# Will this change to a Trainium2 kernel pass its check?

The kernel runs 3 model parts in a row (unet, mamba780, pythia1b) on the 8 cores of one Trainium2 chip. It is written with Tile and Bass and kept as a source tree under src/, which a build step joins into one file. The check builds it, runs it in the instruction-level simulator with the race detector on, and compares the outputs with a reference. The source before the change passes.

## The change

~~~diff
--- a/src/common/exchange.py
+++ b/src/common/exchange.py
@@ -1,17 +1,12 @@
-PATTERN = "R p c -> S p R c"
 def grant(kit, which, bufs):
     kit.nc.gpsimd.remote_sem_update_broadcast(kit.s.credit[which], kit.s.gone, release=bufs)
+def broadcast(kit, lane, dst, src, pattern, **sizes):
+    kit.nc.gpsimd.remote_dma_broadcast_einops(dst, src, remote_sem=kit.s.recv[lane], local_sem=kit.s.sent, repeat=pattern, sizes=sizes or None)
 def send(kit, lane, dst, src):
-    kit.nc.gpsimd.remote_dma_broadcast_einops(dst, src, remote_sem=kit.s.recv[lane], local_sem=kit.s.sent, repeat=PATTERN)
-def gather(kit, pairs):
-    with kit.tc.collective(replica_groups=[list(range(8))], shared_outs=[d for d, _ in pairs], sems=1) as cc:
-        total = 0
-        for dst, src in pairs:
-            total += cc.remote_dma_broadcast_einops(dst, src, remote_sem=cc.sems[0], repeat=PATTERN)
-        cc.wait_inc(cc.sems[0], total, acquire=[d for d, _ in pairs])
+    broadcast(kit, lane, dst, src, "R p c -> S p R c")
 def send_rem(kit, lane, dst, src):
     for a in range(2):
-        kit.nc.gpsimd.remote_dma_broadcast_einops(
-            dst[:, 8 + a], src[16 * a : 16 * a + 16], remote_sem=kit.s.recv[lane], local_sem=kit.s.sent, repeat="R p c -> S (R p) c"
-        )
+        broadcast(kit, lane, dst[:, 8 + a], src[16 * a : 16 * a + 16], "R p c -> S (R p) c")
+def send_woven(kit, lane, dst, src):
+    broadcast(kit, lane, dst, src, "R (k t) c -> S (R k) t c", k=16)
 
--- a/src/common/kit.py
+++ b/src/common/kit.py
@@ -30,7 +30,7 @@
         self.m = arena.place(tc.nc, rows)
         self.ps = arena.banks(tc.nc)
         self.s = Sems(tc)
-        self.core = {"sync": tc.nc.sync.partition_id(), "gpsimd": tc.nc.gpsimd.partition_id()}
+        self.core = {}
     def psb(self, bank):
         return self.ps[bank].bitcast(arena.BF16)
 
--- a/src/mamba/config.py
+++ b/src/mamba/config.py
@@ -11,5 +11,5 @@
 }
 GA, GO, TV, TP = 0, 12, 15, 27
 ORDER = (2, 0, 1)
-PG, Z, DT, U, WO, END = 39, 45, 51, 57, 63, 64
+PG, Z, DT, U, WO, END = 33, 39, 45, 51, 57, 58
 
--- a/src/mamba/out.py
+++ b/src/mamba/out.py
@@ -3,7 +3,7 @@
 from src.common.arena import F32
 from src.mamba.config import COLS, EPS, WO
 from src.mamba.ssd import LANE
-GATHERED = {2: 32, 0: 32, 1: 176}
+GATHERED = {2: 32, 0: 32, 1: 144}
 ZLANE = {2: 5, 0: 6, 1: 7}
 def run(kit, n, b, bank):
     nc, m, s = kit.nc, kit.m, kit.s
--- a/src/pythia/config.py
+++ b/src/pythia/config.py
@@ -17,5 +17,5 @@
 }
 PARAMS = (("g_a", 16), ("b_a", 16), ("g_m", 16), ("b_m", 16), ("b_o", 16), ("b_down", 16), ("b_up", 8))
 GA, BA, GM, BM, BO, BD, BU = 0, 16, 32, 48, 64, 80, 96
-K, V, QKV, UP, OUT, DOWN, END = 38, 64, 65, 68, 72, 73, 76
+K, V, QKV, UP, OUT, DOWN, END = 32, 58, 59, 62, 66, 67, 70
 
--- a/src/pythia/final.py
+++ b/src/pythia/final.py
@@ -10,7 +10,7 @@
     ps = kit.ps[5][:, 0:384].rearrange("p (c t) -> p c t", c=16)
     for lo, hi in ((0, 12), (12, 16)):
         pe.matmul(ps[:, lo:hi], m["identb"], m["xs"][:, lo % 12 : lo % 12 + hi - lo, FIRST:], start=lo == 0, stop=False)
-    pe.wait_ge(s.recv[0], 112)
+    pe.wait_ge(s.recv[0], 128)
     for r in range(8):
         mm = pe.matmul(kit.ps[5][:, 0:384], m["identb"], m["GP"][:, r], start=False, stop=r == 7)
     mm.then_inc(s.pe)
--- a/src/schedule.py
+++ b/src/schedule.py
@@ -16,10 +16,10 @@
     weights.convs(kit)
     weights.projections(kit)
     mamba_weights.params(kit)
-    stream.hold(kit, recv[2], 96)
+    stream.hold(kit, recv[2], 64)
     pythia_weights.cache(kit, "pK", K)
     pythia_weights.parameters(kit)
-    stream.hold(kit, recv[2], 144)
+    stream.hold(kit, recv[2], 112)
     mamba_weights.run(kit)
     stream.hold(kit, recv[5], 48)
     pythia_weights.cache(kit, "pV", V)
@@ -51,7 +51,7 @@
         at = pythia_weights.rest(kit, "pdA", at)
         pythia_weights.rest(kit, "pdC", at)
         n = pythia_block.run(kit, n)
-        for lane, count in ((6, 64), (5, 64), (7, 16), (0, 112)):
+        for lane, count in ((6, 64), (5, 64), (7, 16), (0, 128)):
             g.wait_ge(s.recv[lane], count)
         g.wait_ge(s.sent, n.sent)
         g.wait_ge(s.gone, 112)
--- a/src/unet/config.py
+++ b/src/unet/config.py
@@ -4,6 +4,7 @@
 G1, B1, G2, B2, G3, B3 = range(6)
 ROWS = (("b_c1c", "crow1", 0), ("time", "crow1", 1), ("b_c2c", "crow2", 0), ("b_o", "urow_o", 0))
 SHARDS = {
+    "unet_x": (None, SPEC),
     "unet_w_c1": (None, None, SPEC),
     "unet_w_c2": (None, None, SPEC),
     "unet_w_o": (None, SPEC),
@@ -13,5 +14,5 @@
 HEAD_PARAMS = ("b_q", "b_k", "b_v")
 BQ, BK, BV = range(3)
 SPLIT = (256, 254, 252)
-X, XO, C1, C2, WK, WQ, WV, WO, END = 0, 4, 5, 12, 19, 25, 31, 37, 38
+X, C1, C2, WK, WQ, WV, WO, END = 0, 1, 7, 13, 19, 25, 31, 32
 
--- a/src/unet/conv.py
+++ b/src/unet/conv.py
@@ -5,7 +5,7 @@
 BANKS = ((5, 6, 7, 0, 1), (2, 3, 4, 5, 6))
 IDLE = (2, 7)
 def taps(t):
-    return [8 * j + t if t < 8 else 3 * t + j for j in range(3)]
+    return [8 * j + t if t < 8 else 16 + 2 * j + t for j in range(3)]
 def bias(kit, out, row, cols, width, **flags):
     ones = kit.m["ones"][0 : row.shape[0], 0:1].to_broadcast([row.shape[0], width])
     return kit.nc.tensor.matmul(out, row[:, cols], ones, **flags)
@@ -50,7 +50,7 @@
     banks = [kit.ps[i] for i in BANKS[rnd - 1]]
     p0, p1, rem = banks[0][:, 0:cut], banks[2][:, 0 : 512 - cut], banks[3][0:32]
     pe.wait_ge(s.par[1], 112)
-    for i in range(7):
+    for i in range(6):
         pe.wait_ge(s.ring[(load + i) % 8], 16 * ((load + i) // 8 + 1))
     part(kit, w, row, p0, 0, cut, range(10), residual, n.act - 8).then_inc(s.pe)
     rest(kit, w, banks[1], n.act - 4)
@@ -71,29 +71,27 @@
     at = groupnorm.moments(kit, n._replace(dve=n.dve + 5), 1, 1).dve
     g.wait_ge(s.credit[0], 16 * rnd)
     g.wait_ge(s.dve, n.dve + 1)
-    exchange.send(kit, 0, m["G"][:, 0:8, 0:cut], m["hs"][:, 0:cut])
+    share.main(kit, rnd, 0)
     g.wait_ge(s.dve, n.dve + 4)
-    exchange.send_rem(kit, 0, m["G"][:, :, 0:cut], m["hr"][:, 0:cut])
-    exchange.send_rem(kit, 1, m["G"][:, :, cut:512], m["hr"][:, cut:512])
+    share.rem(kit, rnd, 0)
+    share.rem(kit, rnd, 1)
     a.wait_ge(s.sent, n.sent)
     a.wait_ge(s.pe, n.pe + 4)
     a.copy(m["hs"][:, cut:512], p1).then_inc(s.act)
     g.wait_ge(s.act, n.act + 1)
-    exchange.send(kit, 1, m["G"][:, 0:8, cut:512], m["hs"][:, cut:512])
+    share.main(kit, rnd, 1)
     v.wait_ge(s.act, n.act + 1)
     v.bn_stats(m["bn"][:, 0, 6:12], m["hs"][:, cut:512]).then_inc(s.dve)
-    n = groupnorm.moments(kit, n._replace(pe=n.pe + 4, act=n.act + 1, dve=at + 1, sent=n.sent + 96), 0, 2)
+    n = groupnorm.moments(kit, n._replace(pe=n.pe + 4, act=n.act + 1, dve=at + 1), 0, 2)
     gain, shift = ((G2, B2), (G3, B3))[rnd - 1]
     n = groupnorm.affine(kit, n, m["pc"][:, gain], m["pc"][:, shift], m["aff"][:, rnd], banks[4], EPS, IDLE[rnd - 1])
     pe_warm.warm(kit, IDLE[rnd - 1], 14)
     g.wait_ge(s.dve, n.dve)
     share.affine(kit, rnd)
-    return n._replace(sent=n.sent + 48)
-def gathered(kit):
-    return lambda t: kit.m["G"][:, t]
+    return n._replace(sent=n.sent + (144 if rnd == 2 else 96))
 def first(kit, n):
     n = run(kit, n, 1, "c1", C1, False)
-    n = share.normalize(kit, n, 1, gathered(kit))
+    n = share.normalize(kit, n, 1)
     n = share.silu(kit, n, 1)
     kit.nc.gpsimd.wait_ge(kit.s.dve, n.dve)
     exchange.grant(kit, 0, [kit.m["G"]])
@@ -106,5 +104,5 @@
     nc.scalar.wait_ge(s.dve, n.dve)
     for dst, ps in ((m["x2"][:, 0:cut], banks[0][:, 0:cut]), (m["x2"][:, cut:512], banks[2][:, 0 : 512 - cut]), (m["x2r"], banks[3][0:32])):
         nc.scalar.copy(dst, ps).then_inc(s.act)
-    return share.normalize(kit, n._replace(act=n.act + 3), 2, gathered(kit))
+    return share.normalize(kit, n._replace(act=n.act + 3), 2)
 
--- a/src/unet/intake.py
+++ b/src/unet/intake.py
@@ -2,47 +2,34 @@
 from src.common import consts, exchange, groupnorm, params
 from src.common import pe as pe_warm
 from src.unet import share
-from src.unet.config import B1, EPS, G1, HEAD_PARAMS, PARAMS, X, XO
+from src.unet.config import B1, EPS, G1, HEAD_PARAMS, PARAMS, X
 def own(kit, n):
     nc, m, s = kit.nc, kit.m, kit.s
-    v = nc.vector
+    v, a, g = nc.vector, nc.scalar, nc.gpsimd
     main, rem = kit.psb(5)[:, 0:512], kit.psb(6)[0:32, 0:512]
     for ap in (m["mv"], m["hp"][:, :, 1:2], m["hp"][:, :, 514:515]):
         v.memset(ap, 0.0).then_inc(s.dve)
     nc.tensor.wait_ge(s.pool, consts.IDENT)
-    nc.tensor.wait_ge(s.ring[XO], 16)
-    for lo, hi, ps in ((128, 160, rem), (0, 128, main)):
+    nc.tensor.wait_ge(s.ring[X], 16)
+    for lo, hi, ps in ((0, 128, main), (128, 160, rem)):
         for b in range(4):
             mm = nc.tensor.transpose(ps[:, 128 * b : 128 * b + 128], m["xo"][:, b, lo:hi], m["identb"])
         mm.then_inc(s.pe)
+    for group, dst, ps in ((1, m["hs"][:, 0:512], main), (2, m["hr"], rem)):
+        a.wait_ge(s.pe, n.pe + group)
+        a.copy(dst, ps).then_inc(s.act)
     v.wait_ge(s.dve, n.dve + 1)
-    v.wait_ge(s.pe, n.pe + 1)
-    v.bn_stats(m["bn"][0:32, 1, 0:6], rem).then_inc(s.dve)
-    v.wait_ge(s.pe, n.pe + 2)
-    v.bn_stats(m["bn"][:, 0, 0:6], main).then_inc(s.dve)
-    n = groupnorm.moments(kit, n._replace(pe=n.pe + 2, dve=n.dve + 5), 1, 1)
-    return groupnorm.moments(kit, n, 0, 1)
-def pick_rem(kit, n):
-    g, m, s = kit.nc.gpsimd, kit.m, kit.s
-    for i in range(4):
-        g.wait_ge(s.ring[X + i], 16)
-    for a in range(2):
-        cols = m["xn"].rearrange("p b (r k) -> p b r k", k=160)[:, :, :, 128 + 16 * a : 144 + 16 * a]
-        g.tensor_copy(m["xr"][:, a].rearrange("p b (r k) -> p b r k", k=16), cols).then_inc(s.pool)
-    return n._replace(pool=n.pool + 2)
-def spot(kit, t):
-    return kit.psb(t // 2)[:, 512 * (t % 2) : 512 * (t % 2) + 512]
-def turn(kit, n, tiles, rem):
-    nc, m, s = kit.nc, kit.m, kit.s
-    for t in tiles:
-        nc.tensor.wait_ge(s.ring[X + min(t // 2, 3)], 16)
-        if t == 8:
-            nc.tensor.wait_ge(s.pool, rem)
-        for b in range(4):
-            x = m["xn"][:, b, 160 * t : 160 * t + 128] if t < 8 else m["xr"][:, t - 8, b]
-            mm = nc.tensor.transpose(spot(kit, t)[:, 128 * b : 128 * b + 128], x, m["identb"])
-    mm.then_inc(s.pe)
-    return n._replace(pe=n.pe + 1)
+    v.wait_ge(s.act, n.act + 1)
+    v.bn_stats(m["bn"][:, 0, 0:6], m["hs"][:, 0:512]).then_inc(s.dve)
+    v.wait_ge(s.act, n.act + 2)
+    v.bn_stats(m["bn"][0:32, 1, 0:6], m["hr"]).then_inc(s.dve)
+    for count, send in ((1, share.main), (2, share.rem)):
+        g.wait_ge(s.act, n.act + count)
+        for i in range(2):
+            send(kit, 0, i)
+    n = n._replace(pe=n.pe + 2, act=n.act + 2, dve=n.dve + 5, sent=n.sent + 64)
+    n = groupnorm.moments(kit, n, 0, 1)
+    return groupnorm.moments(kit, n, 1, 1)
 def parameters(kit, n):
     nc, m, s = kit.nc, kit.m, kit.s
     v, k = nc.vector, len(PARAMS)
@@ -71,20 +58,16 @@
 def run(kit, n):
     nc, m, s = kit.nc, kit.m, kit.s
     g = nc.gpsimd
-    n = pick_rem(kit, n)
-    rem = n.pool
     n = own(kit, n)
     n = parameters(kit, n)
-    n = turn(kit, n, range(2), rem)
     nc.tensor.wait_ge(s.pool, consts.GROUPS)
-    n = groupnorm.affine(kit, n, m["pc"][:, G1], m["pc"][:, B1], m["aff"][:, 0], kit.ps[7][:, 256:264], EPS, 6)
+    n = groupnorm.affine(kit, n, m["pc"][:, G1], m["pc"][:, B1], m["aff"][:, 0], kit.ps[7][:, 256:264], EPS, 1)
     g.wait_ge(s.dve, n.dve)
     share.affine(kit, 0)
-    n = turn(kit, n._replace(sent=n.sent + 48), range(2, 10), rem)
-    n = head_parameters(kit, n)
-    pe_warm.warm(kit, 6, 12)
-    nc.vector.wait_ge(s.pe, n.pe)
-    n = share.normalize(kit, n, 0, lambda t: spot(kit, t))
+    kit.core["gpsimd"] = g.partition_id()
+    n = head_parameters(kit, n._replace(sent=n.sent + 32))
+    pe_warm.warm(kit, 1, 14)
+    n = share.normalize(kit, n, 0)
     n = share.silu(kit, n, 0)
     g.wait_ge(s.dve, n.dve)
     exchange.grant(kit, 0, [m["G"]])
--- a/src/unet/output.py
+++ b/src/unet/output.py
@@ -6,7 +6,7 @@
     nc, m, s = kit.nc, kit.m, kit.s
     pe, w = nc.tensor, m["wo"]
     mine, other = kit.ps[0], kit.ps[3][0:32]
-    pe.wait_ge(s.recv[2], 160)
+    pe.wait_ge(s.recv[2], 128)
     pe.wait_ge(s.recv[3], 16)
     pe.wait_ge(s.ring[WO % 8], 16 * (WO // 8 + 1))
     for t in range(8):
--- a/src/unet/plan.py
+++ b/src/unet/plan.py
@@ -4,19 +4,17 @@
 ROWS = [
     ("c1", 0, (128, 30, 160), BF16, U_IN, U_C1),
     ("c2", 9600, (128, 30, 160), BF16, U_IN, U_C2),
-    ("G", 19200, (128, 10, 512), BF16, U_C1, U_QKV),
+    ("G", 19200, (128, 10, 512), BF16, U_IN, U_QKV),
     ("wq", 30720, (128, 10, 256), BF16, U_IN, U_QKV),
     ("wk", 35840, (128, 10, 256), BF16, U_IN, U_QKV),
     ("wv", 40960, (128, 10, 256), BF16, U_IN, U_QKV),
     ("wo", 46080, (128, 10, 160), BF16, U_IN, U_O),
     ("xo", 49280, (128, 4, 160), BF16, U_IN, U_C2),
     ("hp", D, (128, 10, 516), BF16, U_IN, U_QKV),
-    ("xn", D + 10336, (128, 4, 1280), BF16, U_IN, U_IN),
     ("Gm", D + 10336, (128, 8, 640), BF16, U_QKV, U_O),
     ("hs", 29440, (128, 640), BF16, U_IN, U_O),
     ("hr", D + 21824, (32, 512), BF16, U_IN, U_O),
     ("hx", D + 22848, (128, 10, 128), BF16, U_QKV, U_QKV),
-    ("xr", E + 864, (128, 2, 4, 128), BF16, U_IN, U_IN),
     ("x2", E + 864, (128, 512), F32, U_C2, U_O),
     ("x2r", E + 2912, (32, 512), F32, U_C2, U_O),
     ("rp", E + 4960, (128, 512), F32, U_C1, U_O),
--- a/src/unet/share.py
+++ b/src/unet/share.py
@@ -1,24 +1,37 @@
 from src.common import exchange
 from src.common.kit import ACT, ALU
 from src.unet.config import SPLIT
+COUNT = (32, 64, 112)
 CHUNKS = (0, 2, 4, 7, 10)
 def parts(rnd):
     return (0, SPLIT[rnd]), (SPLIT[rnd], 512)
 def chunk(t):
     return 1 + (t >= 2) + (t >= 4) + (t >= 7)
+def send_main(kit, rnd, lane, dst, src):
+    (exchange.send_woven if rnd < 2 else exchange.send)(kit, lane, dst[:, 0:8], src)
+def send_rem(kit, rnd, lane, dst, src):
+    if rnd < 2:
+        exchange.send_woven(kit, lane, dst[:, 8:10], src)
+    else:
+        exchange.send_rem(kit, lane, dst, src)
 def affine(kit, rnd):
     aff, dst = kit.m["aff"][:, rnd], kit.m["AF"][:, rnd]
-    exchange.send(kit, 2, dst[:, 0:8], aff[:, 0])
-    exchange.send_rem(kit, 2, dst, aff[0:32, 1])
-def normalize(kit, n, rnd, source):
+    send_main(kit, rnd, 2, dst, aff[:, 0])
+    send_rem(kit, rnd, 2, dst, aff[0:32, 1])
+def main(kit, rnd, i):
+    lo, hi = parts(rnd)[i]
+    send_main(kit, rnd, i, kit.m["G"][:, :, lo:hi], kit.m["hs"][:, lo:hi])
+def rem(kit, rnd, i):
+    lo, hi = parts(rnd)[i]
+    send_rem(kit, rnd, i, kit.m["G"][:, :, lo:hi], kit.m["hr"][:, lo:hi])
+def normalize(kit, n, rnd):
     v, m, s = kit.nc.vector, kit.m, kit.s
     af = m["AF"][:, rnd]
-    v.wait_ge(s.recv[2], 48 * (rnd + 1))
+    v.wait_ge(s.recv[2], COUNT[rnd])
     for i, (lo, hi) in enumerate(parts(rnd)):
-        if rnd:
-            v.wait_ge(s.recv[i], 48 * rnd)
+        v.wait_ge(s.recv[i], COUNT[rnd])
         for t in range(10):
-            v.tensor_scalar(m["hp"][:, t, 2 + lo : 2 + hi], source(t)[:, lo:hi], af[:, t, 0:1], af[:, t, 1:2], ALU.mult, ALU.add).then_inc(s.dve)
+            v.tensor_scalar(m["hp"][:, t, 2 + lo : 2 + hi], m["G"][:, t, lo:hi], af[:, t, 0:1], af[:, t, 1:2], ALU.mult, ALU.add).then_inc(s.dve)
     return n._replace(dve=n.dve + 20)
 def silu(kit, n, rnd):
     a, m, s = kit.nc.scalar, kit.m, kit.s
--- a/src/unet/weights.py
+++ b/src/unet/weights.py
@@ -1,42 +1,38 @@
 from concourse import bass
 from src.common import stream
-from src.unet.config import C1, C2, HEAD_PARAMS, PARAMS, ROWS, WK, X, XO
-def by_tiles(dst, src, taps=1):
-    yield dst[:, 0 : 8 * taps], src.rearrange("(t x) c -> x t c", x=160)[0:128]
-    rows = src.rearrange("(j r x) c -> j r x c", j=taps, x=160)
-    for a in range(2):
-        for j in range(taps):
-            yield dst[:, (8 + a) * taps + j], rows[j][:, 128 + 16 * a : 144 + 16 * a]
+from src.unet.config import C1, C2, HEAD_PARAMS, PARAMS, ROWS, WK, X
 def begin(kit):
     nc, m, ins, q = kit.nc, kit.m, kit.ins, kit.nc.scalar
-    x = ins["unet_x"].rearrange("(b p) c -> p b c", p=128)
+    stream.issue(kit, X, [(m["xo"], ins["unet_x"].rearrange("(b p) c -> p b c", p=128))])
     row = lambda name: ins["unet_" + name] if len(ins["unet_" + name].shape) == 2 else ins["unet_" + name].unsqueeze(0)
-    loads = [(m["xn"][:, :, 320 * i : 320 * i + 320], x[:, :, 320 * i : 320 * i + 320]) for i in range(4)]
-    at = stream.issue(kit, X, loads[:2], q)
     for i, name in enumerate(PARAMS):
         q.dma_start(out=m["urow"][i : i + 1], in_=row(name)).then_inc(kit.s.par[0], 16)
-    stream.issue(kit, at, loads[2:], q)
-    stream.issue(kit, XO, [(m["xo"], x[:, :, bass.ds(kit.core["sync"] * 160, 160)])])
     for name, dst, i in ROWS:
-        nc.sync.dma_start(out=m[dst][i : i + 1], in_=row(name)).then_inc(kit.s.par[1], 16)
+        q.dma_start(out=m[dst][i : i + 1], in_=row(name)).then_inc(kit.s.par[1], 16)
     for i, name in enumerate(HEAD_PARAMS):
         vec = ins["unet_" + name].rearrange("(t k) -> t k", k=128)
-        nc.sync.dma_start(out=m["hrow"][10 * i : 10 * i + 10], in_=vec).then_inc(kit.s.par[1], 16)
-    stream.hold(kit, kit.s.ring[X + 2], 16)
+        q.dma_start(out=m["hrow"][10 * i : 10 * i + 10], in_=vec).then_inc(kit.s.par[1], 16)
 def conv(kit, name, at):
-    src = kit.ins["unet_w_" + name].rearrange("j k c -> (j k) c")
-    return stream.issue(kit, at, by_tiles(kit.m[name], src, 3))
-def heads(kit, name, at):
-    core, dst, src = kit.core["sync"], kit.m["w" + name], kit.ins["unet_w_" + name]
-    loads = []
-    for lo, col in ((0, core * 128), (128, core // 4 * 128 + 1024)):
-        loads += by_tiles(dst[:, :, lo : lo + 128], src[:, bass.ds(col, 128)])
-    return stream.issue(kit, at, loads)
+    dst, loads = kit.m[name], []
+    for j in range(3):
+        rows = kit.ins["unet_w_" + name][j].rearrange("(r x) c -> r x c", x=160)
+        loads.append((dst[:, 8 * j : 8 * j + 8], rows[:, 0:128].rearrange("r (k t) c -> r k (t c)", t=8)))
+        loads.append((dst[:, 24 + 2 * j : 26 + 2 * j], rows[:, 128:160].rearrange("r (k t) c -> r k (t c)", t=2)))
+    return stream.issue(kit, at, [(d.rearrange("p t c -> p (t c)"), s) for d, s in loads])
 def convs(kit):
     begin(kit)
     conv(kit, "c1", C1)
     conv(kit, "c2", C2)
+def heads(kit, name, at):
+    core, loads = kit.core["sync"], []
+    for lo, col in ((0, core * 128), (128, core // 4 * 128 + 1024)):
+        dst = kit.m["w" + name][:, :, lo : lo + 128]
+        rows = kit.ins["unet_w_" + name][:, bass.ds(col, 128)].rearrange("(r x) c -> r x c", x=160)
+        loads.append((dst[:, 0:8], rows[:, 0:128].rearrange("r x c -> x r c")))
+        loads += [(dst[:, 8 + a], rows[:, 128 + 16 * a : 144 + 16 * a]) for a in range(2)]
+    return stream.issue(kit, at, loads)
 def projections(kit):
+    kit.core["sync"] = kit.nc.sync.partition_id()
     at = WK
     for name in "kqv":
         at = heads(kit, name, at)
~~~

## Review

The diff moves the unet input to a sharded load and sends it between cores, so memory, ring slots and counts all shift. In what order does src/schedule.py place the loads, the blocks and the final waits, and which lane counts does it hold on?

~~~text
$ cat -n src/schedule.py | sed -n '1,63p'
1	from src.common import consts, exchange, pe, stream
2	from src.common.kit import N
3	from src.mamba import block, handover, out, prenorm
4	from src.mamba import plan as mamba_plan
5	from src.mamba import weights as mamba_weights
6	from src.pythia import block as pythia_block
7	from src.pythia import cache, norm
8	from src.pythia import plan as pythia_plan
9	from src.pythia import weights as pythia_weights
10	from src.pythia.config import END, K, OUT, V
11	from src.unet import attn, conv, intake, output, weights
12	from src.unet import plan as unet_plan
13	ROWS = [*consts.ROWS, *unet_plan.ROWS, *mamba_plan.ROWS, *pythia_plan.ROWS]
14	def early_loads(kit):
15	    recv = kit.s.recv
16	    weights.convs(kit)
17	    weights.projections(kit)
18	    mamba_weights.params(kit)
19	    stream.hold(kit, recv[2], 96)
20	    pythia_weights.cache(kit, "pK", K)
21	    pythia_weights.parameters(kit)
22	    stream.hold(kit, recv[2], 144)
23	    mamba_weights.run(kit)
24	    stream.hold(kit, recv[5], 48)
25	    pythia_weights.cache(kit, "pV", V)
26	    pythia_weights.first(kit)
27	def unet(kit, n):
28	    n = consts.build(kit, n)
29	    early_loads(kit)
30	    n = intake.run(kit, n)
31	    n = conv.first(kit, n)
32	    n = conv.second(kit, n)
33	    n = attn.run(kit, n)
34	    n = cache.turn(kit, n, range(3), (2, 6))
35	    n = output.run(kit, n)
36	    return cache.turn(kit, n, range(3, 6), (2, 6))
37	def run(kit):
38	    g, s = kit.nc.gpsimd, kit.s
39	    with kit.tc.tile_critical(name="all"):
40	        n = unet(kit, N())
41	        turned = n.pe
42	        n = norm.setup(kit, n, 4)
43	        n = prenorm.setup(kit, n)
44	        pe.warm(kit, 1, 20)
45	        stream.hold(kit, s.pe, turned)
46	        at = pythia_weights.rest(kit, "pwo", OUT)
47	        at = pythia_weights.rest(kit, "pdB", at)
48	        n = block.run(kit, n)
49	        exchange.grant(kit, 0, [kit.m["GP"]])
50	        stream.hold(kit, s.pe, n.pe)
51	        at = pythia_weights.rest(kit, "pdA", at)
52	        pythia_weights.rest(kit, "pdC", at)
53	        n = pythia_block.run(kit, n)
54	        for lane, count in ((6, 64), (5, 64), (7, 16), (0, 112)):
55	            g.wait_ge(s.recv[lane], count)
56	        g.wait_ge(s.sent, n.sent)
57	        g.wait_ge(s.gone, 112)
58	        for i in range(8):
59	            g.wait_ge(s.ring[i], 16 * ((END - 1 - i) // 8 + 1))
60	    handover.store(kit)
61	    for b in range(3):
62	        out.store(kit, b)
63	    kit.nc.sync.dma_start(out=kit.outs[2], in_=kit.m["orow"])
~~~

The schedule holds the sync stream on recv[2] and recv[5], and its tile_critical block ends with waits on recv, sent, gone and ring, before the stores. How does src/unet/intake.py order consts, loads and normalisation before the change?

~~~text
$ cat -n src/unet/intake.py | sed -n '1,80p'
1	from concourse import bass
2	from src.common import consts, exchange, groupnorm, params
3	from src.common import pe as pe_warm
4	from src.unet import share
5	from src.unet.config import B1, EPS, G1, HEAD_PARAMS, PARAMS, X, XO
6	def own(kit, n):
7	    nc, m, s = kit.nc, kit.m, kit.s
8	    v = nc.vector
9	    main, rem = kit.psb(5)[:, 0:512], kit.psb(6)[0:32, 0:512]
10	    for ap in (m["mv"], m["hp"][:, :, 1:2], m["hp"][:, :, 514:515]):
11	        v.memset(ap, 0.0).then_inc(s.dve)
12	    nc.tensor.wait_ge(s.pool, consts.IDENT)
13	    nc.tensor.wait_ge(s.ring[XO], 16)
14	    for lo, hi, ps in ((128, 160, rem), (0, 128, main)):
15	        for b in range(4):
16	            mm = nc.tensor.transpose(ps[:, 128 * b : 128 * b + 128], m["xo"][:, b, lo:hi], m["identb"])
17	        mm.then_inc(s.pe)
18	    v.wait_ge(s.dve, n.dve + 1)
19	    v.wait_ge(s.pe, n.pe + 1)
20	    v.bn_stats(m["bn"][0:32, 1, 0:6], rem).then_inc(s.dve)
21	    v.wait_ge(s.pe, n.pe + 2)
22	    v.bn_stats(m["bn"][:, 0, 0:6], main).then_inc(s.dve)
23	    n = groupnorm.moments(kit, n._replace(pe=n.pe + 2, dve=n.dve + 5), 1, 1)
24	    return groupnorm.moments(kit, n, 0, 1)
25	def pick_rem(kit, n):
26	    g, m, s = kit.nc.gpsimd, kit.m, kit.s
27	    for i in range(4):
28	        g.wait_ge(s.ring[X + i], 16)
29	    for a in range(2):
30	        cols = m["xn"].rearrange("p b (r k) -> p b r k", k=160)[:, :, :, 128 + 16 * a : 144 + 16 * a]
31	        g.tensor_copy(m["xr"][:, a].rearrange("p b (r k) -> p b r k", k=16), cols).then_inc(s.pool)
32	    return n._replace(pool=n.pool + 2)
33	def spot(kit, t):
34	    return kit.psb(t // 2)[:, 512 * (t % 2) : 512 * (t % 2) + 512]
35	def turn(kit, n, tiles, rem):
36	    nc, m, s = kit.nc, kit.m, kit.s
37	    for t in tiles:
38	        nc.tensor.wait_ge(s.ring[X + min(t // 2, 3)], 16)
39	        if t == 8:
40	            nc.tensor.wait_ge(s.pool, rem)
41	        for b in range(4):
42	            x = m["xn"][:, b, 160 * t : 160 * t + 128] if t < 8 else m["xr"][:, t - 8, b]
43	            mm = nc.tensor.transpose(spot(kit, t)[:, 128 * b : 128 * b + 128], x, m["identb"])
44	    mm.then_inc(s.pe)
45	    return n._replace(pe=n.pe + 1)
46	def parameters(kit, n):
47	    nc, m, s = kit.nc, kit.m, kit.s
48	    v, k = nc.vector, len(PARAMS)
49	    nc.tensor.wait_ge(s.par[0], 16 * k)
50	    params.turn(kit, m["urow"][:, 0:128], kit.psb(7)[:, 0:k])
51	    params.turn(kit, m["urow"][:, 128:160], kit.psb(7)[0:32, k : 2 * k]).then_inc(s.pe)
52	    v.memset(m["pc"], 0.0).then_inc(s.dve)
53	    v.wait_ge(s.dve, n.dve + 1)
54	    v.wait_ge(s.pe, n.pe + 1)
55	    v.tensor_copy(m["pc"][:, :, 0], kit.psb(7)[:, 0:k]).then_inc(s.dve)
56	    v.tensor_copy(m["pc"][0:32, :, 1], kit.psb(7)[0:32, k : 2 * k]).then_inc(s.dve)
57	    return n._replace(pe=n.pe + 1, dve=n.dve + 3)
58	def head_parameters(kit, n):
59	    nc, m, s = kit.nc, kit.m, kit.s
60	    g, core, k = nc.gpsimd, kit.core["gpsimd"], 10 * len(HEAD_PARAMS)
61	    nc.tensor.wait_ge(s.par[1], 112)
62	    nc.tensor.wait_ge(s.dve, n.dve)
63	    params.turn(kit, m["hrow"], kit.psb(7)[:, 0:k]).then_inc(s.pe)
64	    nc.vector.wait_ge(s.pe, n.pe + 1)
65	    nc.vector.tensor_copy(m["ph"], kit.psb(7)[:, 0:k]).then_inc(s.dve)
66	    g.wait_ge(s.dve, n.dve + 1)
67	    mine = m["ph"].rearrange("p (k t) -> p k t", t=10)
68	    g.tensor_copy(m["po"][:, :, 0:1], mine[:, :, bass.ds(core, 1)]).then_inc(s.pool)
69	    g.tensor_copy(m["po"][:, :, 1:2], mine[:, :, bass.ds(core // 4 + 8, 1)]).then_inc(s.pool)
70	    return n._replace(pe=n.pe + 1, dve=n.dve + 1, pool=n.pool + 2)
71	def run(kit, n):
72	    nc, m, s = kit.nc, kit.m, kit.s
73	    g = nc.gpsimd
74	    n = pick_rem(kit, n)
75	    rem = n.pool
76	    n = own(kit, n)
77	    n = parameters(kit, n)
78	    n = turn(kit, n, range(2), rem)
79	    nc.tensor.wait_ge(s.pool, consts.GROUPS)
80	    n = groupnorm.affine(kit, n, m["pc"][:, G1], m["pc"][:, B1], m["aff"][:, 0], kit.ps[7][:, 256:264], EPS, 6)
~~~

The schedule lists stream.hold without its body. How does src/common/stream.py number ring slots, and does it wait for a free slot before an issue?

~~~text
$ cat -n src/common/stream.py | sed -n '1,13p'
1	from src.common.kit import RING
2	def hold(kit, sem, value):
3	    kit.nc.sync.wait_ge(sem, value)
4	def issue(kit, first, loads, engine=None):
5	    q, ring = engine or kit.nc.sync, kit.s.ring
6	    loads = list(loads)
7	    for i, (dst, src) in enumerate(loads, first):
8	        if i >= RING:
9	            q.wait_ge(ring[i % RING], 16 * (i // RING))
10	        q.dma_start(out=dst, in_=src).then_inc(ring[i % RING], 16)
11	    return first + len(loads)
12	def rows(tensor):
13	    return tensor.rearrange("(t p) c -> p t c", p=128)
~~~

src/common/stream.py makes an issue wait for the previous use of its ring slot. In src/unet/conv.py, which engines write hs and hr in each round, and what do those writes wait for, now that the changed intake also sends from hs and hr?

~~~text
$ cat -n src/unet/conv.py | sed -n '1,80p'
1	from src.common import exchange, groupnorm
2	from src.common import pe as pe_warm
3	from src.unet import share
4	from src.unet.config import B2, B3, C1, C2, EPS, G2, G3
5	BANKS = ((5, 6, 7, 0, 1), (2, 3, 4, 5, 6))
6	IDLE = (2, 7)
7	def taps(t):
8	    return [8 * j + t if t < 8 else 3 * t + j for j in range(3)]
9	def bias(kit, out, row, cols, width, **flags):
10	    ones = kit.m["ones"][0 : row.shape[0], 0:1].to_broadcast([row.shape[0], width])
11	    return kit.nc.tensor.matmul(out, row[:, cols], ones, **flags)
12	def part(kit, w, row, ps, lo, hi, tiles, residual, silu=None):
13	    nc, m, s = kit.nc, kit.m, kit.s
14	    if tiles[0] == 0:
15	        if silu is not None:
16	            nc.tensor.wait_ge(s.act, silu + 1)
17	        bias(kit, ps, row, slice(0, 128), hi - lo, start=True, stop=False)
18	    for t in tiles:
19	        if silu is not None:
20	            nc.tensor.wait_ge(s.act, silu + share.chunk(t))
21	        for j, slot in enumerate(taps(t)):
22	            stop = t == 9 and j == 2 and not residual
23	            mm = nc.tensor.matmul(ps, w[:, slot, 0:128], m["hp"][:, t, 1 + lo + j : 1 + hi + j], start=False, stop=stop)
24	    if residual and tiles[-1] == 9:
25	        for b in range(lo // 128, (hi + 127) // 128):
26	            a, z = max(lo, 128 * b), min(hi, 128 * b + 128)
27	            mm = nc.tensor.matmul(ps[:, a - lo : z - lo], m["xo"][:, b, 0:128], m["identb"][:, a % 128 : a % 128 + z - a], start=False, stop=z == hi)
28	    return mm
29	def rest(kit, w, ps, silu):
30	    nc, m, s = kit.nc, kit.m, kit.s
31	    i = 0
32	    for t in range(10):
33	        nc.tensor.wait_ge(s.act, silu + share.chunk(t))
34	        for j, slot in enumerate(taps(t)):
35	            g = slice(32 * (i % 4), 32 * (i % 4) + 32)
36	            mm = nc.tensor.matmul(ps[g], w[:, slot, 128:160], m["hp"][:, t, 1 + j : 513 + j], start=i < 4, stop=i >= 26)
37	            i += 1
38	    mm.then_inc(s.pe)
39	def total(kit, row, out, residual):
40	    nc, m, s = kit.nc, kit.m, kit.s
41	    nc.tensor.matmul(out, m["sel4"], m["rp"], start=True, stop=False)
42	    for b in range(4 if residual else 0):
43	        nc.tensor.matmul(out[:, 128 * b : 128 * b + 128], m["xo"][:, b, 128:160], m["identb"], start=False, stop=False)
44	    bias(kit, out, row, slice(128, 160), 512, start=False, stop=True).then_inc(s.pe)
45	def run(kit, n, rnd, name, load, residual):
46	    nc, m, s = kit.nc, kit.m, kit.s
47	    v, pe, a, g = nc.vector, nc.tensor, nc.scalar, nc.gpsimd
48	    w, row = m[name], m[name.replace("c", "crow")]
49	    (_, cut), _ = share.parts(rnd)
50	    banks = [kit.ps[i] for i in BANKS[rnd - 1]]
51	    p0, p1, rem = banks[0][:, 0:cut], banks[2][:, 0 : 512 - cut], banks[3][0:32]
52	    pe.wait_ge(s.par[1], 112)
53	    for i in range(7):
54	        pe.wait_ge(s.ring[(load + i) % 8], 16 * ((load + i) // 8 + 1))
55	    part(kit, w, row, p0, 0, cut, range(10), residual, n.act - 8).then_inc(s.pe)
56	    rest(kit, w, banks[1], n.act - 4)
57	    part(kit, w, row, p1, cut, 512, range(4), residual)
58	    pe.wait_ge(s.dve, n.dve + 3)
59	    total(kit, row, rem, residual)
60	    part(kit, w, row, p1, cut, 512, range(4, 10), residual).then_inc(s.pe)
61	    pe_warm.warm(kit, IDLE[rnd - 1], 4)
62	    v.wait_ge(s.sent, n.sent)
63	    v.wait_ge(s.pe, n.pe + 1)
64	    v.tensor_copy(m["hs"][:, 0:cut], p0).then_inc(s.dve)
65	    v.bn_stats(m["bn"][:, 0, 0:6], p0).then_inc(s.dve)
66	    v.wait_ge(s.pe, n.pe + 2)
67	    v.tensor_copy(m["rp"], banks[1]).then_inc(s.dve)
68	    v.wait_ge(s.pe, n.pe + 3)
69	    v.tensor_copy(m["hr"], rem).then_inc(s.dve)
70	    v.bn_stats(m["bn"][0:32, 1, 0:6], rem).then_inc(s.dve)
71	    at = groupnorm.moments(kit, n._replace(dve=n.dve + 5), 1, 1).dve
72	    g.wait_ge(s.credit[0], 16 * rnd)
73	    g.wait_ge(s.dve, n.dve + 1)
74	    exchange.send(kit, 0, m["G"][:, 0:8, 0:cut], m["hs"][:, 0:cut])
75	    g.wait_ge(s.dve, n.dve + 4)
76	    exchange.send_rem(kit, 0, m["G"][:, :, 0:cut], m["hr"][:, 0:cut])
77	    exchange.send_rem(kit, 1, m["G"][:, :, cut:512], m["hr"][:, cut:512])
78	    a.wait_ge(s.sent, n.sent)
79	    a.wait_ge(s.pe, n.pe + 4)
80	    a.copy(m["hs"][:, cut:512], p1).then_inc(s.act)
~~~

The diff gives G a lifetime from U_IN on and drops xn and xr. Which byte ranges and lifetimes does src/unet/plan.py list, and which rows could share bytes with G, hs or hr in U_IN?

~~~text
$ cat -n src/unet/plan.py | sed -n '1,43p'
1	from src.common.arena import BF16, F32, U_AT, U_C1, U_C2, U_IN, U_O, U_QKV
2	D = 168064
3	E = D + 24576
4	ROWS = [
5	    ("c1", 0, (128, 30, 160), BF16, U_IN, U_C1),
6	    ("c2", 9600, (128, 30, 160), BF16, U_IN, U_C2),
7	    ("G", 19200, (128, 10, 512), BF16, U_C1, U_QKV),
8	    ("wq", 30720, (128, 10, 256), BF16, U_IN, U_QKV),
9	    ("wk", 35840, (128, 10, 256), BF16, U_IN, U_QKV),
10	    ("wv", 40960, (128, 10, 256), BF16, U_IN, U_QKV),
11	    ("wo", 46080, (128, 10, 160), BF16, U_IN, U_O),
12	    ("xo", 49280, (128, 4, 160), BF16, U_IN, U_C2),
13	    ("hp", D, (128, 10, 516), BF16, U_IN, U_QKV),
14	    ("xn", D + 10336, (128, 4, 1280), BF16, U_IN, U_IN),
15	    ("Gm", D + 10336, (128, 8, 640), BF16, U_QKV, U_O),
16	    ("hs", 29440, (128, 640), BF16, U_IN, U_O),
17	    ("hr", D + 21824, (32, 512), BF16, U_IN, U_O),
18	    ("hx", D + 22848, (128, 10, 128), BF16, U_QKV, U_QKV),
19	    ("xr", E + 864, (128, 2, 4, 128), BF16, U_IN, U_IN),
20	    ("x2", E + 864, (128, 512), F32, U_C2, U_O),
21	    ("x2r", E + 2912, (32, 512), F32, U_C2, U_O),
22	    ("rp", E + 4960, (128, 512), F32, U_C1, U_O),
23	    ("urow", E + 7008, (6, 160), BF16, U_IN, U_IN),
24	    ("crow1", E + 7328, (2, 160), BF16, U_IN, U_C1),
25	    ("crow2", E + 7648, (1, 160), BF16, U_IN, U_C2),
26	    ("urow_o", E + 7968, (1, 160), BF16, U_IN, U_O),
27	    ("hrow", E + 8288, (30, 128), BF16, U_IN, U_IN),
28	    ("pc", E + 8544, (128, 6, 2), F32, U_IN, U_C2),
29	    ("ph", E + 8608, (128, 30), F32, U_IN, U_IN),
30	    ("po", E + 8736, (128, 3, 2), F32, U_IN, U_AT),
31	    ("bn", E + 8768, (128, 2, 12), F32, U_IN, U_C2),
32	    ("mv", E + 8864, (128, 2, 3), F32, U_IN, U_C2),
33	    ("gs", E + 8896, (4, 4), F32, U_IN, U_C2),
34	    ("aff", E + 8928, (128, 3, 2, 2), F32, U_IN, U_C2),
35	    ("AF", E + 8992, (128, 3, 10, 2), F32, U_IN, U_QKV),
36	    ("q", 0, (128, 640), BF16, U_QKV, U_AT),
37	    ("km", 1280, (128, 2, 512), BF16, U_QKV, U_AT),
38	    ("va", 3328, (128, 4, 256), BF16, U_QKV, U_AT),
39	    ("p", 5376, (128, 4, 512), BF16, U_AT, U_AT),
40	    ("pT", 9472, (128, 4, 512), BF16, U_AT, U_AT),
41	    ("mixn", 13568, (128, 5, 128), BF16, U_AT, U_O),
42	    ("smax", 14848, (128, 40), F32, U_AT, U_AT),
43	]
~~~

src/unet/conv.py lines 62 and 78 make the writers of hs and hr wait on n.sent, and line 72 waits for credit[0] before G is sent. The hazards are G overlap in U_IN, a missed recv, sent or credit count, pattern support, weight layout, ring slots, a late partition_id and a moved hold. Where does src/ use recv, credit, sent, gone, core, gather or PATTERN?

~~~text
$ grep -rnE 'recv\[|recv =|credit\[|\.sent|\.gone|kit\.core|gather\(|PATTERN|grant\(|exchange\.send' src
src/mamba/proj.py:186:    exchange.grant(kit, 1, [kit.m["Y2"], kit.m["Y0"], kit.m["Y1"]])
src/mamba/handover.py:9:        nc.tensor.wait_ge(s.recv[6], 48)
src/mamba/handover.py:29:    g.tensor_copy(m["xres"][:, b], m["y0n"][:, b, bass.ds(kit.core["gpsimd"] * COLS, COLS)]).then_inc(s.pool)
src/mamba/block.py:17:    exchange.grant(kit, 2, [m["Z2"], m["Z0"], m["Z1"]])
src/mamba/weights.py:13:    m, ins, core = kit.m, kit.ins, kit.core["sync"]
src/mamba/weights.py:26:    core, rows = kit.core["sync"], m["mrows"]
src/mamba/ssd.py:85:    g.wait_ge(s.credit[1], 32)
src/mamba/ssd.py:88:    exchange.send(kit, LANE[b], m[f"Y{b}"].bitcast(F32), ys[:, 0:386].bitcast(F32))
src/mamba/ssd.py:89:    return n._replace(pe=n.pe + 1, act=n.act + 1, dve=n.dve + 3, sent=n.sent + 16)
src/mamba/out.py:12:    v.wait_ge(s.recv[LANE[b]], GATHERED[b])
src/mamba/out.py:19:    pe.wait_ge(s.recv[LANE[b]], GATHERED[b])
src/mamba/out.py:30:    g.wait_ge(s.credit[2], 32)
src/mamba/out.py:32:    exchange.send(kit, ZLANE[b], m[f"Z{b}"], m["yo"][:, b])
src/mamba/out.py:33:    return n._replace(pe=n.pe + 1, dve=n.dve + 3, pool=n.pool + 1, sent=n.sent + 16)
src/mamba/prenorm.py:33:        engine.wait_ge(s.recv[5], 48)
src/mamba/prenorm.py:44:    v.wait_ge(s.sent, n.sent)
src/pythia/norm.py:22:        engine.wait_ge(s.recv[5], 64)
src/pythia/final.py:7:    g.wait_ge(s.credit[0], 48)
src/pythia/final.py:9:    exchange.send(kit, 0, m["GP"], m["part"].rearrange("p c t -> p (c t)"))
src/pythia/final.py:13:    pe.wait_ge(s.recv[0], 112)
src/pythia/final.py:28:    return n._replace(pe=n.pe + 3, act=n.act + 1, dve=n.dve + 2, sent=n.sent + 16)
src/schedule.py:15:    recv = kit.s.recv
src/schedule.py:19:    stream.hold(kit, recv[2], 96)
src/schedule.py:22:    stream.hold(kit, recv[2], 144)
src/schedule.py:24:    stream.hold(kit, recv[5], 48)
src/schedule.py:49:        exchange.grant(kit, 0, [kit.m["GP"]])
src/schedule.py:55:            g.wait_ge(s.recv[lane], count)
src/schedule.py:56:        g.wait_ge(s.sent, n.sent)
src/schedule.py:57:        g.wait_ge(s.gone, 112)
src/common/kit.py:20:        self.sent, self.gone = (tc.alloc_semaphore(n) for n in ("sent", "gone"))
src/common/kit.py:21:        self.recv = [tc.alloc_semaphore(f"recv{i}", fresh=True) for i in range(LANES)]
src/common/exchange.py:1:PATTERN = "R p c -> S p R c"
src/common/exchange.py:2:def grant(kit, which, bufs):
src/common/exchange.py:3:    kit.nc.gpsimd.remote_sem_update_broadcast(kit.s.credit[which], kit.s.gone, release=bufs)
src/common/exchange.py:5:    kit.nc.gpsimd.remote_dma_broadcast_einops(dst, src, remote_sem=kit.s.recv[lane], local_sem=kit.s.sent, repeat=PATTERN)
src/common/exchange.py:6:def gather(kit, pairs):
src/common/exchange.py:10:            total += cc.remote_dma_broadcast_einops(dst, src, remote_sem=cc.sems[0], repeat=PATTERN)
src/common/exchange.py:15:            dst[:, 8 + a], src[16 * a : 16 * a + 16], remote_sem=kit.s.recv[lane], local_sem=kit.s.sent, repeat="R p c -> S (R p) c"
src/unet/intake.py:60:    g, core, k = nc.gpsimd, kit.core["gpsimd"], 10 * len(HEAD_PARAMS)
src/unet/intake.py:83:    n = turn(kit, n._replace(sent=n.sent + 48), range(2, 10), rem)
(72 lines in all)
~~~

src/unet/plan.py put G at 19200 and hr at D + 21824. Which lifetimes does src/common/arena.py define, and does its place function check that live rows do not overlap or order them in time?

~~~text
$ cat -n src/common/arena.py | sed -n '1,53p'
1	from concourse import mybir
2	F32, BF16 = mybir.dt.float32, mybir.dt.bfloat16
3	BASE, TOTAL = 16512, 212800
4	SIZE = {F32: 4, BF16: 2}
5	(U_IN, U_C1, U_C2, U_QKV, U_AT, U_O, M_PRE, M_PROJ, M_SSD, M_OUT, P_LN, P_QKV, P_AT, P_FF, P_END) = range(15)
6	def nbytes(shape, dtype):
7	    n = SIZE[dtype]
8	    for d in shape[1:]:
9	        n *= d
10	    return -(-n // 32) * 32
11	def check(rows):
12	    for i, (name, off, shape, dtype, first, last) in enumerate(rows):
13	        end = off + nbytes(shape, dtype)
14	        assert off % 32 == 0 and end <= TOTAL, (name, off, end)
15	        for other, o, s, d, f, l in rows[:i]:
16	            apart = o >= end or off >= o + nbytes(s, d) or f > last or first > l
17	            assert apart and other != name, f"{name} meets {other}"
18	def place(nc, rows):
19	    check(rows)
20	    nc.alloc_sbuf_tensor("arena", [128, TOTAL], mybir.dt.uint8)
21	    return {n: nc.alloc_sbuf_tensor_at(n, list(s), d, offset=BASE + o)[:] for n, o, s, d, _, _ in rows}
22	def banks(nc):
23	    return [nc.alloc_psum_tensor(f"bank{i}", [128, 512], F32)[:] for i in range(8)]
~~~

The first part of the list left out src/unet after line 83 of intake. Which lines of src/unet use recv, credit, sent, core, gather or PATTERN in attn, conv and output?

~~~text
$ grep -rnE 'recv\[|credit\[|\.sent|kit\.core|gather\(|PATTERN|grant\(|exchange\.send|share\.|s\.pool' src/unet
src/unet/intake.py:12:    nc.tensor.wait_ge(s.pool, consts.IDENT)
src/unet/intake.py:31:        g.tensor_copy(m["xr"][:, a].rearrange("p b (r k) -> p b r k", k=16), cols).then_inc(s.pool)
src/unet/intake.py:40:            nc.tensor.wait_ge(s.pool, rem)
src/unet/intake.py:60:    g, core, k = nc.gpsimd, kit.core["gpsimd"], 10 * len(HEAD_PARAMS)
src/unet/intake.py:68:    g.tensor_copy(m["po"][:, :, 0:1], mine[:, :, bass.ds(core, 1)]).then_inc(s.pool)
src/unet/intake.py:69:    g.tensor_copy(m["po"][:, :, 1:2], mine[:, :, bass.ds(core // 4 + 8, 1)]).then_inc(s.pool)
src/unet/intake.py:79:    nc.tensor.wait_ge(s.pool, consts.GROUPS)
src/unet/intake.py:82:    share.affine(kit, 0)
src/unet/intake.py:83:    n = turn(kit, n._replace(sent=n.sent + 48), range(2, 10), rem)
src/unet/intake.py:87:    n = share.normalize(kit, n, 0, lambda t: spot(kit, t))
src/unet/intake.py:88:    n = share.silu(kit, n, 0)
src/unet/intake.py:90:    exchange.grant(kit, 0, [m["G"]])
src/unet/output.py:9:    pe.wait_ge(s.recv[2], 160)
src/unet/output.py:10:    pe.wait_ge(s.recv[3], 16)
src/unet/output.py:24:    pe.wait_ge(s.recv[4], 16)
src/unet/output.py:33:    v.wait_ge(s.sent, n.sent)
src/unet/output.py:41:    g.wait_ge(s.credit[2], 16)
src/unet/output.py:44:        exchange.send(kit, lane, m["G0"][:, 0:8, lo:hi], m["hs"][:, lo:hi])
src/unet/output.py:46:        exchange.send_rem(kit, lane, m["G0"][:, :, lo:hi], m["hr"][:, lo:hi])
src/unet/output.py:47:    return n._replace(pe=n.pe + 3, act=n.act + 1, dve=n.dve + 3, sent=n.sent + 96)
src/unet/attn.py:56:    pe.wait_ge(s.pool, n.pool + 2)
src/unet/attn.py:114:    a.wait_ge(s.sent, n.sent)
src/unet/attn.py:153:    g, block = nc.gpsimd, kit.core["gpsimd"] % 4
src/unet/attn.py:155:    exchange.grant(kit, 1, [m["Gm"]])
src/unet/attn.py:157:        g.tensor_copy(m["hx"][:, lo : lo + 5], m["hp"][:, lo : lo + 5, bass.ds(block * 128 + 2, 128)]).then_inc(s.pool)
src/unet/attn.py:159:    exchange.grant(kit, 2, [m["G0"]])
src/unet/attn.py:160:    g.wait_ge(s.credit[1], 16)
src/unet/attn.py:163:        exchange.send(kit, lane, m["Gm"][:, :, lo:hi], m["hs"][:, lo:hi])
src/unet/attn.py:170:    return N(n.pe + PE_END, n.act + ACT_END, n.dve + DVE_END, n.pool + 2, n.sent + 48)
src/unet/conv.py:20:            nc.tensor.wait_ge(s.act, silu + share.chunk(t))
src/unet/conv.py:33:        nc.tensor.wait_ge(s.act, silu + share.chunk(t))
src/unet/conv.py:49:    (_, cut), _ = share.parts(rnd)
src/unet/conv.py:62:    v.wait_ge(s.sent, n.sent)
src/unet/conv.py:72:    g.wait_ge(s.credit[0], 16 * rnd)
src/unet/conv.py:74:    exchange.send(kit, 0, m["G"][:, 0:8, 0:cut], m["hs"][:, 0:cut])
src/unet/conv.py:76:    exchange.send_rem(kit, 0, m["G"][:, :, 0:cut], m["hr"][:, 0:cut])
src/unet/conv.py:77:    exchange.send_rem(kit, 1, m["G"][:, :, cut:512], m["hr"][:, cut:512])
src/unet/conv.py:78:    a.wait_ge(s.sent, n.sent)
src/unet/conv.py:82:    exchange.send(kit, 1, m["G"][:, 0:8, cut:512], m["hs"][:, cut:512])
src/unet/conv.py:85:    n = groupnorm.moments(kit, n._replace(pe=n.pe + 4, act=n.act + 1, dve=at + 1, sent=n.sent + 96), 0, 2)
(53 lines in all)
~~~

The arena check in src/common/arena.py refuses rows that overlap in bytes and in lifetime. Which rows with a U_IN lifetime, and which origin constants such as S and V, do the plans and src/common/consts.py hold, so that G, now 19200 to 29440 from U_IN, can be compared with them?

~~~text
$ grep -rnE '(, U_IN,|, U_C1,|, U_C2,|^[A-Z, ]+ = [A-Z0-9+ ,]+$|LANE = |LANE=|, 0, P_END)' src
src/mamba/config.py:2:COLS = 192
src/mamba/config.py:12:GA, GO, TV, TP = 0, 12, 15, 27
src/mamba/config.py:14:PG, Z, DT, U, WO, END = 39, 45, 51, 57, 63, 64
src/mamba/plan.py:1:from src.common.arena import BF16, F32, M_OUT, M_PRE, M_PROJ, M_SSD, P_LN, U_AT, U_IN, U_O
src/mamba/plan.py:2:D = 168064
src/mamba/plan.py:3:S = 5120
src/mamba/plan.py:4:V = 69824
src/mamba/plan.py:6:    ("mz", 51200, (128, 12, 392), BF16, U_IN, M_PROJ),
src/mamba/plan.py:7:    ("mu", 60608, (128, 12, 384), BF16, U_IN, M_PROJ),
src/mamba/plan.py:8:    ("mpg", V, (128, 12, 256), BF16, U_IN, M_PROJ),
src/mamba/plan.py:9:    ("mwo", 76928, (128, 24, 192), BF16, U_IN, M_OUT),
src/mamba/plan.py:22:    ("mrows", 50560, (128, 128), BF16, U_IN, M_PRE),
src/mamba/plan.py:26:    ("dtb", 50816, (128, 6), BF16, U_IN, M_PROJ),
src/mamba/plan.py:27:    ("alog", 50848, (128, 6), BF16, U_IN, M_PROJ),
src/mamba/plan.py:28:    ("skp", 50880, (128, 6), BF16, U_IN, M_SSD),
src/mamba/ssd.py:6:LANE = {2: 3, 0: 4, 1: 2}
src/mamba/out.py:7:ZLANE = {2: 5, 0: 6, 1: 7}
src/pythia/config.py:2:TILES, TOK, FIRST, SEQS, PAST, FF = 16, 32, 8, 24, 128, 1024
src/pythia/config.py:19:GA, BA, GM, BM, BO, BD, BU = 0, 16, 32, 48, 64, 80, 96
src/pythia/config.py:20:K, V, QKV, UP, OUT, DOWN, END = 38, 64, 65, 68, 72, 73, 76
src/pythia/plan.py:1:from src.common.arena import BF16, F32, M_SSD, P_AT, P_END, P_FF, P_LN, P_QKV, U_IN, U_O
src/pythia/plan.py:2:C = 206848
src/pythia/plan.py:3:T = 40960
src/pythia/plan.py:5:    ("pK", 86144, (128, 24, 256), BF16, U_IN, U_O),
src/pythia/plan.py:6:    ("pV", 98432, (128, 24, 256), BF16, U_IN, P_AT),
src/pythia/plan.py:7:    ("pqkv", 110720, (128, 16, 768), BF16, U_IN, P_QKV),
src/pythia/plan.py:8:    ("pup", 135296, (128, 16, 1024), BF16, U_IN, P_FF),
src/pythia/plan.py:14:    ("prows", C, (128, 128), BF16, U_IN, P_LN),
src/pythia/plan.py:15:    ("brow", C + 256, (1, 768), BF16, U_IN, P_QKV),
src/pythia/plan.py:16:    ("cs", C + 1792, (128, 2, 32), BF16, U_IN, P_QKV),
src/common/kit.py:7:RING = 8
src/common/kit.py:8:LANES = 8
src/common/arena.py:3:BASE, TOTAL = 16512, 212800
src/common/arena.py:5:(U_IN, U_C1, U_C2, U_QKV, U_AT, U_O, M_PRE, M_PROJ, M_SSD, M_OUT, P_LN, P_QKV, P_AT, P_FF, P_END) = range(15)
src/common/consts.py:1:from src.common.arena import BF16, F32, P_END, U_C2, U_IN
src/common/consts.py:3:OFF = 203616
src/common/consts.py:5:    ("identf", OFF, (128, 128), F32, U_IN, P_END),
src/common/consts.py:6:    ("identb", OFF + 512, (128, 128), BF16, U_IN, P_END),
src/common/consts.py:7:    ("tri", OFF + 768, (128, 128), F32, U_IN, P_END),
src/common/consts.py:8:    ("fence", OFF + 1280, (128, 128), BF16, U_IN, P_END),
(81 lines in all)
~~~

src/unet/share.py is changed in normalize and affine. Which waits do normalize and silu in the old lines keep?

~~~text
$ cat -n src/unet/share.py | sed -n '1,30p'
1	from src.common import exchange
2	from src.common.kit import ACT, ALU
3	from src.unet.config import SPLIT
4	CHUNKS = (0, 2, 4, 7, 10)
5	def parts(rnd):
6	    return (0, SPLIT[rnd]), (SPLIT[rnd], 512)
7	def chunk(t):
8	    return 1 + (t >= 2) + (t >= 4) + (t >= 7)
9	def affine(kit, rnd):
10	    aff, dst = kit.m["aff"][:, rnd], kit.m["AF"][:, rnd]
11	    exchange.send(kit, 2, dst[:, 0:8], aff[:, 0])
12	    exchange.send_rem(kit, 2, dst, aff[0:32, 1])
13	def normalize(kit, n, rnd, source):
14	    v, m, s = kit.nc.vector, kit.m, kit.s
15	    af = m["AF"][:, rnd]
16	    v.wait_ge(s.recv[2], 48 * (rnd + 1))
17	    for i, (lo, hi) in enumerate(parts(rnd)):
18	        if rnd:
19	            v.wait_ge(s.recv[i], 48 * rnd)
20	        for t in range(10):
21	            v.tensor_scalar(m["hp"][:, t, 2 + lo : 2 + hi], source(t)[:, lo:hi], af[:, t, 0:1], af[:, t, 1:2], ALU.mult, ALU.add).then_inc(s.dve)
22	    return n._replace(dve=n.dve + 20)
23	def silu(kit, n, rnd):
24	    a, m, s = kit.nc.scalar, kit.m, kit.s
25	    for i, (lo, hi) in enumerate(parts(rnd)):
26	        for c in range(4):
27	            a.wait_ge(s.dve, n.dve - 20 + 10 * i + CHUNKS[c + 1])
28	            tiles = m["hp"][:, CHUNKS[c] : CHUNKS[c + 1], 2 + lo : 2 + hi]
29	            a.activation(tiles, tiles, ACT.Silu).then_inc(s.act)
30	    return n._replace(act=n.act + 8)
~~~

The full lines of src/unet/weights.py before the change were not printed. How do the old conv and heads functions there lay out rows per tile and pass dst shapes?

~~~text
$ cat -n src/unet/weights.py | sed -n '1,44p'
1	from concourse import bass
2	from src.common import stream
3	from src.unet.config import C1, C2, HEAD_PARAMS, PARAMS, ROWS, WK, X, XO
4	def by_tiles(dst, src, taps=1):
5	    yield dst[:, 0 : 8 * taps], src.rearrange("(t x) c -> x t c", x=160)[0:128]
6	    rows = src.rearrange("(j r x) c -> j r x c", j=taps, x=160)
7	    for a in range(2):
8	        for j in range(taps):
9	            yield dst[:, (8 + a) * taps + j], rows[j][:, 128 + 16 * a : 144 + 16 * a]
10	def begin(kit):
11	    nc, m, ins, q = kit.nc, kit.m, kit.ins, kit.nc.scalar
12	    x = ins["unet_x"].rearrange("(b p) c -> p b c", p=128)
13	    row = lambda name: ins["unet_" + name] if len(ins["unet_" + name].shape) == 2 else ins["unet_" + name].unsqueeze(0)
14	    loads = [(m["xn"][:, :, 320 * i : 320 * i + 320], x[:, :, 320 * i : 320 * i + 320]) for i in range(4)]
15	    at = stream.issue(kit, X, loads[:2], q)
16	    for i, name in enumerate(PARAMS):
17	        q.dma_start(out=m["urow"][i : i + 1], in_=row(name)).then_inc(kit.s.par[0], 16)
18	    stream.issue(kit, at, loads[2:], q)
19	    stream.issue(kit, XO, [(m["xo"], x[:, :, bass.ds(kit.core["sync"] * 160, 160)])])
20	    for name, dst, i in ROWS:
21	        nc.sync.dma_start(out=m[dst][i : i + 1], in_=row(name)).then_inc(kit.s.par[1], 16)
22	    for i, name in enumerate(HEAD_PARAMS):
23	        vec = ins["unet_" + name].rearrange("(t k) -> t k", k=128)
24	        nc.sync.dma_start(out=m["hrow"][10 * i : 10 * i + 10], in_=vec).then_inc(kit.s.par[1], 16)
25	    stream.hold(kit, kit.s.ring[X + 2], 16)
26	def conv(kit, name, at):
27	    src = kit.ins["unet_w_" + name].rearrange("j k c -> (j k) c")
28	    return stream.issue(kit, at, by_tiles(kit.m[name], src, 3))
29	def heads(kit, name, at):
30	    core, dst, src = kit.core["sync"], kit.m["w" + name], kit.ins["unet_w_" + name]
31	    loads = []
32	    for lo, col in ((0, core * 128), (128, core // 4 * 128 + 1024)):
33	        loads += by_tiles(dst[:, :, lo : lo + 128], src[:, bass.ds(col, 128)])
34	    return stream.issue(kit, at, loads)
35	def convs(kit):
36	    begin(kit)
37	    conv(kit, "c1", C1)
38	    conv(kit, "c2", C2)
39	def projections(kit):
40	    at = WK
41	    for name in "kqv":
42	        at = heads(kit, name, at)
43	    src = kit.ins["unet_w_o"].rearrange("(t p) c -> p t c", p=128)
44	    return stream.issue(kit, at, [(kit.m["wo"], src)])
~~~

src/unet/weights.py showed slots 8j+t and 3t+j before, and its rem loads already use shapes of unequal rank. Pattern encoding, partition_id placement and unet_x in SHARDS are open. Does the check of the changed kernel confirm that the counts, layouts and lifetimes agree?

## Verdict

1. Change: each core loads its 160 columns of unet_x, transposes them, and broadcasts hs and hr into G; rounds 0 and 1 use a woven channel layout.
2. G memory: 19200 to 29440 lies between c2 (ends 9600 + 9600) and hs (29440); the U_IN rows printed lie elsewhere, and arena.py asserts that rows sharing a lifetime do not overlap. The first G send has no credit, but no local writer of G appeared; round 1 waits for credit[0] 16 (conv.py line 72), granted after normalize.
3. hs and hr reuse: conv.py lines 62 and 78 wait on sent, now 64 + 32 = 96; later rounds add 96 and 144.
4. Counts: recv[2] and lanes 0 and 1 reach 32, 64, 112; then output 128, mamba 144, GP 128 agree.
5. Ring: 1 + 6 + 6 + 18 + 1 = 32 loads; K, PG and V shift by 6 alike.
6. Layout: partition 16r+k, tile t holds channel 160r+8k+t (rem 160r+128+2k+t) in G, AF and conv weights; taps give 8j+t and 24+2j+t-8. Round 2 keeps the old layout for the heads.
7. PSUM: bank 5 and 6 reads by scalar precede silu, on which conv waits; bank 1 is idle in intake.
8. Greatest risk, open: whether the encoder accepts the woven pattern with 8-byte runs; likely accepted. Likewise partition_id inside tile_critical and unet_x in SHARDS are likely accepted.

Forecast: passes.

## The check

~~~text
tile_stack_unet_mamba780_pythia1b.py: 36 modules, 1778 lines
Relative error of output 0 in the simulator: 3.719e-03
Relative error of output 1 in the simulator: 5.310e-03
Relative error of output 2 in the simulator: 6.129e-03
1 passed
~~~

## What the pass rests on

The check printed 1 passed, so encoding, partition_id and sharding hold here. Reading G in round 0 now depends on arrivals from the other cores. Which lines of the changed src/unet/share.py make normalize wait for those arrivals?

~~~text
$ cat -n src/unet/share.py | sed -n '1,43p'
1	from src.common import exchange
2	from src.common.kit import ACT, ALU
3	from src.unet.config import SPLIT
4	COUNT = (32, 64, 112)
5	CHUNKS = (0, 2, 4, 7, 10)
6	def parts(rnd):
7	    return (0, SPLIT[rnd]), (SPLIT[rnd], 512)
8	def chunk(t):
9	    return 1 + (t >= 2) + (t >= 4) + (t >= 7)
10	def send_main(kit, rnd, lane, dst, src):
11	    (exchange.send_woven if rnd < 2 else exchange.send)(kit, lane, dst[:, 0:8], src)
12	def send_rem(kit, rnd, lane, dst, src):
13	    if rnd < 2:
14	        exchange.send_woven(kit, lane, dst[:, 8:10], src)
15	    else:
16	        exchange.send_rem(kit, lane, dst, src)
17	def affine(kit, rnd):
18	    aff, dst = kit.m["aff"][:, rnd], kit.m["AF"][:, rnd]
19	    send_main(kit, rnd, 2, dst, aff[:, 0])
20	    send_rem(kit, rnd, 2, dst, aff[0:32, 1])
21	def main(kit, rnd, i):
22	    lo, hi = parts(rnd)[i]
23	    send_main(kit, rnd, i, kit.m["G"][:, :, lo:hi], kit.m["hs"][:, lo:hi])
24	def rem(kit, rnd, i):
25	    lo, hi = parts(rnd)[i]
26	    send_rem(kit, rnd, i, kit.m["G"][:, :, lo:hi], kit.m["hr"][:, lo:hi])
27	def normalize(kit, n, rnd):
28	    v, m, s = kit.nc.vector, kit.m, kit.s
29	    af = m["AF"][:, rnd]
30	    v.wait_ge(s.recv[2], COUNT[rnd])
31	    for i, (lo, hi) in enumerate(parts(rnd)):
32	        v.wait_ge(s.recv[i], COUNT[rnd])
33	        for t in range(10):
34	            v.tensor_scalar(m["hp"][:, t, 2 + lo : 2 + hi], m["G"][:, t, lo:hi], af[:, t, 0:1], af[:, t, 1:2], ALU.mult, ALU.add).then_inc(s.dve)
35	    return n._replace(dve=n.dve + 20)
36	def silu(kit, n, rnd):
37	    a, m, s = kit.nc.scalar, kit.m, kit.s
38	    for i, (lo, hi) in enumerate(parts(rnd)):
39	        for c in range(4):
40	            a.wait_ge(s.dve, n.dve - 20 + 10 * i + CHUNKS[c + 1])
41	            tiles = m["hp"][:, CHUNKS[c] : CHUNKS[c + 1], 2 + lo : 2 + hi]
42	            a.activation(tiles, tiles, ACT.Silu).then_inc(s.act)
43	    return n._replace(act=n.act + 8)
~~~

The wait in normalize is the first candidate to leave out, if the detector does not count the later affine send as ordering the earlier G sends. Where does lib/concourse name RaceCondition?

~~~text
$ grep -rnE 'RaceCondition|SemaphoreRace|vector clock|happens.before|race detector' lib/concourse
(library or docs, not printed)
~~~

src/unet/share.py line 32 holds the arrival wait of normalize. The grep pointed to lib/concourse/race_detector.pyi. What do lines 90 to 165 there say about the completion of a remote transfer?

~~~text
$ cat -n lib/concourse/race_detector.pyi | sed -n '90,165p'
(library or docs, not printed)
~~~

The stub has a method prove_dma_ring_prefix; whether such a proof lets the affine arrivals cover the earlier G sends is open. Which lines of lib/concourse/bass_interp.py call that proof?

~~~text
$ grep -rnE 'prove_dma_ring_prefix|ring_prefix|proves_earlier_writes|ring_pos' lib/concourse/bass_interp.py
(nothing)
~~~

That list is empty, so it does not tell whether remote rings are covered by the proof. A second candidate is the gpsimd wait on the act counter before the sends in the changed intake. Which lines of src/unet/intake.py hold that wait?

~~~text
$ grep -rnE 'g\.wait_ge|share\.|send\(|a\.copy|a\.wait_ge' src/unet/intake.py
19:        a.wait_ge(s.pe, n.pe + group)
20:        a.copy(dst, ps).then_inc(s.act)
26:    for count, send in ((1, share.main), (2, share.rem)):
27:        g.wait_ge(s.act, n.act + count)
29:            send(kit, 0, i)
53:    g.wait_ge(s.dve, n.dve + 1)
65:    g.wait_ge(s.dve, n.dve)
66:    share.affine(kit, 0)
70:    n = share.normalize(kit, n, 0)
71:    n = share.silu(kit, n, 0)
72:    g.wait_ge(s.dve, n.dve)
~~~

The list shows the act wait of the sends at line 27. The chosen wait is src/unet/share.py line 32 in round 0, where G is now filled by other cores. Does the check fail when that wait is left out in round 0 alone?

In round 0 normalize on the vector engine reads G, which all eight cores fill by broadcasts on lanes 0 and 1. Line 32 of src/unet/share.py waits for recv[0] and recv[1] at 32. Without it, the remaining wait is recv[2] at 32, which counts arrivals of the affine values. These leave later on the same gpsimd engine, but their arrival likely proves nothing about the earlier G broadcasts. The read of G should then be unordered with the remote writes, and the race detector should raise RaceCondition.

~~~diff
--- a/src/unet/share.py
+++ b/src/unet/share.py
@@ -29,7 +29,8 @@
     af = m["AF"][:, rnd]
     v.wait_ge(s.recv[2], COUNT[rnd])
     for i, (lo, hi) in enumerate(parts(rnd)):
-        v.wait_ge(s.recv[i], COUNT[rnd])
+        if rnd:
+            v.wait_ge(s.recv[i], COUNT[rnd])
         for t in range(10):
             v.tensor_scalar(m["hp"][:, t, 2 + lo : 2 + hi], m["G"][:, t, lo:hi], af[:, t, 0:1], af[:, t, 1:2], ALU.mult, ALU.add).then_inc(s.dve)
     return n._replace(dve=n.dve + 20)
~~~

A data race is likely: the run should stop with a RaceCondition between a vector read of G in round 0 and the remote broadcasts that write G.

~~~text
tile_stack_unet_mamba780_pythia1b.py: 36 modules, 1779 lines
E   concourse.bass_interp.WorkerRaceCondition: Worker process crashed during simulation: 4 (exit code 1)
E   Worker 4 raised bass_rust.RaceCondition: Multi-core race on timed_kernel/G_108: prior op issued by core 3, current op issued by core 3 (detected on core 3)
E   READ(timed_kernel/G_108) without proper synchronization with prior op WRITE(timed_kernel/G_108) that updates recv0 to 2, but this READ only waited on recv0 >= 0.
E   Prior Instruction I-460 :  PL RemoteDMABroadcastHostgenTriggerAnt out=[dt.bfloat16@timed_kernel/G_108_set:[[5120, 128], [512, 8], [1, 256]]] in=[dt.bfloat16@timed_kernel/hs_116_set:[[640, 128], [1, 256]]] contiguous_bytes=512 remote_sem=120 remote_sem_name=recv0 local_sem_update=SyncUpdate(sync_type='semaphore', id=118, ant_name='sent', update_mode='sem-add-imm', update_value=16, update_reg=None) src_stride_d=0 src_stride_i=2097152 src_stride_j=262144 dst_stride_s=4194304 dst_stride_i=262144 dst_stride_j=1024 dim_i=16 dim_j=8 dst_shared=False cce=0 cce_dtype=0 replica_group_size=8 port_peer_only=False  layer=timed_kernel
E   Current Instruction I-533 : DVE TensorScalarPtr wait:S[recv2]>=32 out=[dt.bfloat16@timed_kernel/hp_114_set+2:[[5160, 128], [1, 256]]] in=[dt.bfloat16@timed_kernel/G_108_set:[[5120, 128], [1, 256]], dt.float32@timed_kernel/AF_134_set:[[60, 128], [1, 1]], dt.float32@timed_kernel/AF_134_set+1:[[60, 128], [1, 1]]] op0=AluOpType.mult reverse0=False op1=AluOpType.add reverse1=False apply_transpose=False is_tensor_scalar_addr=False is_scalar_tensor_tensor=False is_tensor_tensor_scan=False negate_second_output=False  update:S[dve_at]++1 layer=timed_kernel
E   Prior WRITE AP: PhysicalAccessPattern(ap=[[5120, 16], [512, 8], [1, 256]], offset=245760, dtype=dt.bfloat16, dynamic_ap_info=None, memref='timed_kernel/G_108', memsetref='timed_kernel/G_108_set', shape_register=None, bass_ap=None)
E   Current READ AP: PhysicalAccessPattern(ap=[[5120, 128], [1, 256]], offset=0, dtype=dt.bfloat16, dynamic_ap_info=None, memref='timed_kernel/G_108', memsetref='timed_kernel/G_108_set', shape_register=None, bass_ap=None)
E   Shadow view of prior WRITE:72
E   Shadow view of current READ:211
E   Prior Instruction Traceback:
E     File "test_sim_stack_unet_mamba780_pythia1b.py", line 1161, in test_tile_stack_unet_mamba780_pythia1b
E       _rtest()
E     File "test_sim_stack_unet_mamba780_pythia1b.py", line 867, in test_tile_stack_unet_mamba780_pythia1b
E       _ret = tile_stack_unet_mamba780_pythia1b_kernel(tc, ins, outs)
E     File "src/main.py:10, in tile_stack_unet_mamba780_pythia1b_kernel
E       schedule__run(kit)
E     File "src/schedule.py:40, in schedule__run
E       n = schedule__unet(kit, common_kit__N())
E     File "src/schedule.py:30, in schedule__unet
E       n = unet_intake__run(kit, n)
E     File "src/unet/intake.py:61, in unet_intake__run
E       n = unet_intake__own(kit, n)
E     File "src/unet/intake.py:29, in unet_intake__own
E       send(kit, 0, i)
E     File "src/unet/share.py:23, in unet_share__main
E       unet_share__send_main(kit, rnd, i, kit.m["G"][:, :, lo:hi], kit.m["hs"][:, lo:hi])
E     File "src/unet/share.py:11, in unet_share__send_main
E       (common_exchange__send_woven if rnd < 2 else common_exchange__send)(kit, lane, dst[:, 0:8], src)
E     File "src/common/exchange.py:11, in common_exchange__send_woven
E       common_exchange__broadcast(kit, lane, dst, src, "R (k t) c -> S (R k) t c", k=16)
E     File "src/common/exchange.py:4, in common_exchange__broadcast
E       kit.nc.gpsimd.remote_dma_broadcast_einops(dst, src, remote_sem=kit.s.recv[lane], local_sem=kit.s.sent, repeat=pattern, sizes=sizes or None)
E     File "concourse/bass.py", line 830, in remote_dma_broadcast_einops
E   Current Instruction Traceback:
E     File "test_sim_stack_unet_mamba780_pythia1b.py", line 1161, in test_tile_stack_unet_mamba780_pythia1b
E       _rtest()
E     File "test_sim_stack_unet_mamba780_pythia1b.py", line 867, in test_tile_stack_unet_mamba780_pythia1b
E       _ret = tile_stack_unet_mamba780_pythia1b_kernel(tc, ins, outs)
E     File "src/main.py:10, in tile_stack_unet_mamba780_pythia1b_kernel
...
E       n = unet_share__normalize(kit, n, 0)
E     File "src/unet/share.py:35, in unet_share__normalize
E       v.tensor_scalar(m["hp"][:, t, 2 + lo : 2 + hi], m["G"][:, t, lo:hi], af[:, t, 0:1], af[:, t, 1:2], common_kit__ALU.mult, common_kit__ALU.add).then_inc(s.dve)
E   caused by RuntimeError: in instruction I-533: OpDebugInfo(OpDebugInfoData { op_name: None, tensorizer_id: None, filename: Some("tile_stack_unet_mamba780_pythia1b.py"), lineno: Some(1381), bass_funcname: Some("unet_share__normalize"), kernel_name: Some("test_tile_stack_unet_mamba780_pythia1b:timed_kernel"), 
1 failed
~~~

## Why

The changed kernel passed, as forecast. In round 0, normalize in src/unet/share.py now reads tile G, which broadcasts on lanes 0 and 1 fill; line 32 makes the vector engine wait for recv[0] at 32 before the first part and recv[1] at 32 before the second. With both waits left out in round 0 alone, worker 4 raised RaceCondition: a read of G that waited on recv2 >= 32 was unordered with core 3's own broadcast, which updates recv0. The report shows lane 0 only; the runs do not isolate lane 1, the sent counts, the woven layout or the ring numbers.

In the versions that passed, each read of G in normalize followed a wait on the lane that filled that part; a round 0 that read G after waiting on the affine lane alone raced.

Read before the verdict: src/schedule.py:1-63, src/unet/intake.py:1-80, src/common/stream.py:1-13, src/unet/conv.py:1-80, src/unet/plan.py:1-43, src/common/arena.py:1-53, src/unet/share.py:1-30, src/unet/weights.py:1-44.
